# Will this change to a Trainium2 kernel pass its check?

The kernel runs 3 model parts in a row (gemma1b, dsv2, olmo1) on the 8 cores of one Trainium2 chip. It is written with Tile and Bass and kept as a source tree under src/, which a build step joins into one file. The check builds it, runs it in the instruction-level simulator with the race detector on, and compares the outputs with a reference. The source before the change passes.

## The change

~~~diff
--- a/src/common/consts.py
+++ b/src/common/consts.py
@@ -26,6 +26,8 @@
     "eps": (CONST + 7424, [128, 6], F32),
     "ones32": (CONST + 7456, [128, 1], F32),
     "weights2": (CONST + 7488, [128, 2], BF16),
+    **{f"prb{i}": (160000 + 32 * i, [16, 2], BF16) for i in range(7)},
+    "prbg": (CONST + 7520, [128, 8, 2], BF16),
     "cs1": (CONST + 5536, [128, 2, 48], BF16),
     "csq": (CONST + 5728, [128, 2, 192], BF16),
     "y0t": (CONST + 6528, [128, 9, 48], BF16),
--- a/src/common/exchange.py
+++ b/src/common/exchange.py
@@ -17,6 +17,17 @@
         self._send(i, mine, repeat=pattern)
     def scatter(self, i, mine, pattern="R p S n t -> S p R n t"):
         self._send(i, mine, rearrange=pattern)
+    def probe(self, base, mine, every):
+        tc, cc = self.tc, self.cc
+        for arm in tc.SwitchCoreId(engines=[mybir.EngineType.Pool], n=128):
+            rank = arm.logical % 8
+            if rank:
+                pid, rid, mask = _route(arm, 0)
+                cc.remote_dma(every[rank - 1][:16], mine, remote_sem=cc.sems[base + rank - 1], pid=pid, routing_id=rid, dma_engine_mask=mask)
+            else:
+                phys = [logical_to_physical_core_id(arm.logical + r, arm.node_id_4) for r in range(8)]
+                for r in range(1, 8):
+                    cc.wait_inc(cc.sems[base + r - 1], get_dma_mask_from_physical(phys[r], phys[0]).bit_count(), acquire=[every[r - 1][:16]], block_collective=True)
     def last_send(self):
         return self.cc.last_trigger
     def to_rank0(self, i, mine, place):
--- a/src/schedule.py
+++ b/src/schedule.py
@@ -92,6 +92,10 @@
     down0, down1 = g_layer.lower_loads(env, g)
     more = d_layer.attention_loads(env, d)
     stream.run(([more["w_kv"]], down0, down1, [more["w_q"]], [more["w_lift"]], more["w_o"]))
+    P = [getattr(env.c, f"prb{i}") for i in range(7)]
+    with Round(env.tc, [p[:] for p in P] + [env.c.prbg[:]]) as r:
+        r.gather(7, env.c.ones[:, 0:2], "R p t -> S p R t")
+        r.probe(0, d.wkv[:16, 0, 0:2], P)
     d_ffn.prepare(env, d.gate0, d.gate1, d.up0)
     d_keys.prepare(env, d)
     keys = d_layer.fold_kv(env, d, lambda i: range(3 * i - 12, 3 * i - 9) if i >= 4 else ())
~~~

## Review

The change adds tiles prb0 to prb6 and prbg, a probe method, and a Round in src/schedule.py. This look asks how src/common/exchange.py defines Round, gather, the semaphores and the entry and exit of the block.

~~~text
$ cat -n src/common/exchange.py | sed -n '1,80p'
1	from concourse import mybir
2	from concourse.libnrt import get_dma_mask_from_physical, logical_to_physical_core_id, PhysicalAddress
3	CHIP = [list(range(8))]
4	class Round:
5	    def __init__(self, tc, into):
6	        self.tc, self.into = tc, into
7	    def __enter__(self):
8	        self.ctx = self.tc.collective(replica_groups=CHIP, shared_outs=self.into, sems=len(self.into))
9	        self.cc = self.ctx.__enter__()
10	        return self
11	    def __exit__(self, *exc):
12	        return self.ctx.__exit__(*exc)
13	    def _send(self, i, mine, **how):
14	        count = self.cc.remote_dma_broadcast_einops(self.into[i], mine, remote_sem=self.cc.sems[i], **how)
15	        self.cc.wait_inc(self.cc.sems[i], count, acquire=[self.into[i]])
16	    def gather(self, i, mine, pattern="R p n t -> S p R n t"):
17	        self._send(i, mine, repeat=pattern)
18	    def scatter(self, i, mine, pattern="R p S n t -> S p R n t"):
19	        self._send(i, mine, rearrange=pattern)
20	    def last_send(self):
21	        return self.cc.last_trigger
22	    def to_rank0(self, i, mine, place):
23	        tc, cc, every = self.tc, self.cc, self.into[i]
24	        for arm in tc.SwitchCoreId(engines=[mybir.EngineType.Pool], n=128):
25	            rank = arm.logical % 8
26	            if rank:
27	                pid, rid, mask = _route(arm, 0)
28	                cc.remote_dma(place(rank), mine, remote_sem=cc.sems[i], pid=pid, routing_id=rid, dma_engine_mask=mask)
29	            else:
30	                phys = [logical_to_physical_core_id(arm.logical + r, arm.node_id_4) for r in range(8)]
31	                total = sum(get_dma_mask_from_physical(p, phys[0]).bit_count() for p in phys[1:])
32	                cc.wait_inc(cc.sems[i], total, acquire=[every])
33	def _route(arm, rank):
34	    phys = logical_to_physical_core_id(arm.logical - arm.logical % 8 + rank, arm.node_id_4)
35	    to = PhysicalAddress.from_phys(phys, node_id=arm.node_id_4)
36	    return to.pnc, to.rid, get_dma_mask_from_physical(int(arm) % 128, phys)
37	def on_rank0(tc, body):
38	    for arm in tc.SwitchCoreId(engines=[mybir.EngineType.SP], n=128):
39	        if arm.logical % 8 == 0:
40	            body()
~~~

Lines 4 to 19 of src/common/exchange.py leave the placement of the new tiles undecided. This look asks which addresses src/common/consts.py gives the constants, and what CONST is.

~~~text
$ cat -n src/common/consts.py | sed -n '1,80p'
1	import math
2	from concourse import mybir
3	from src.common.arena import BF16, CONST, F32
4	ALU, ACT = mybir.AluOpType, mybir.ActivationFunctionType
5	FAR = -1e30
6	D1, D2 = math.sqrt(1152.0), math.sqrt(2048.0)
7	GAINS = {
8	    "gemma1b_g_a": (0, 9, 1.0, 1.0), "gemma1b_g_a2": (9, 9, 1.0, D1), "gemma1b_g_m": (18, 9, 1.0, D1), "gemma1b_g_m2": (27, 9, 1.0, D1),
9	    "gemma1b_g_kn": (36, 2, 0.0, 16.0), "gemma1b_g_qn": (38, 2, 0.0, 1.0),
10	    "dsv2_g_a": (40, 16, 0.0, 1.0), "dsv2_g_m": (56, 16, 0.0, D2), "dsv2_g_c": (72, 4, 0.0, math.sqrt(512.0)), "olmo1_g_a": (76, 16, 0.0, D2),
11	}
12	LATER = 40
13	ROWS = 94
14	TABLE = {
15	    "ident": (CONST, [128, 128], BF16),
16	    "ones": (CONST + 256, [128, 128], BF16),
17	    "ident32": (CONST + 512, [128, 128], F32),
18	    "turn32": (CONST + 1024, [128, 128], BF16),
19	    "turn64": (CONST + 1280, [128, 128], BF16),
20	    "gain": (CONST + 1536, [128, ROWS], F32),
21	    "mask1": (CONST + 1920, [128, 2, 384], BF16),
22	    "mask2": (CONST + 3456, [128, 2, 256], BF16),
23	    "cos2": (CONST + 4480, [128, 256], BF16),
24	    "sin2": (CONST + 4992, [128, 256], BF16),
25	    "pos": (CONST + 5504, [128, 6], F32),
26	    "eps": (CONST + 7424, [128, 6], F32),
27	    "ones32": (CONST + 7456, [128, 1], F32),
28	    "weights2": (CONST + 7488, [128, 2], BF16),
29	    "cs1": (CONST + 5536, [128, 2, 48], BF16),
30	    "csq": (CONST + 5728, [128, 2, 192], BF16),
31	    "y0t": (CONST + 6528, [128, 9, 48], BF16),
32	}
33	EPS = [1152 * 1e-6, 256 * 1e-12, 2048 * 1e-6, 512 * 1e-12, 1e-6]
34	LOG_EXP, GELU, SILU = "natural_log_exp_and_others", "gelu_apprx_tanh_and_others", "silu_and_others"
35	def gain(c, name):
36	    first, rows, _, _ = GAINS[name]
37	    return c.gain[:, first : first + rows]
~~~

Exchange lines 4 to 11 show what Round does with the tiles passed to it. This look asks what src/schedule.py runs before and after the inserted Round.

~~~text
$ cat -n src/schedule.py | sed -n '60,139p'
60	    setup.identity(nc, env.lanes, env.c, t)
61	    with Round(tc, [g.kvall[:], g.ysums0[:], g.ysums1[:], g.hall0[:], g.hall1[:], g.hallc[:]]) as r:
62	        g_entry.own(env, g, t)
63	        setup.fill_gains(nc, env.lanes, env.arena, env.c, t)
64	        setup.fill_own(nc, env.lanes, env.arena, env.c, t)
65	        g_keys.run(env, g, t)
66	        r.gather(0, g.kvo[:])
67	        stream.sent(env.lanes)
68	        stream.gate()
69	        lifts = g_layer.lift_loads(env, g)
70	        stream.run(([wo], [lifts[0]], [lifts[1]]))
71	        setup.fill_queries(nc, env.lanes, env.arena, env.c, t)
72	        setup.mask(nc, env.lanes, env.c, t)
73	        g_queries.run(env, g)
74	        g_entry.residual(env, g)
75	        g_scores.run(env, g)
76	        setup.load_rest(nc, env.ins, env.c, t)
77	        g_mix.run(env, g)
78	        r.scatter(1, g.yhead0[:])
79	        r.scatter(2, g.yhead1[:])
80	        stream.sent(env.lanes)
81	        stream.gate()
82	        stream.batch(lifts[2])
83	        g_attn_out.run(env, g)
84	        r.gather(3, g.h20[:])
85	        r.gather(4, g.h21[:])
86	        stream.sent(env.lanes, [g.pause])
87	        r.gather(5, g.h2c[:])
88	        setup.fill_rest(nc, env.lanes, env.arena, env.c, t)
89	def gemma_ffn(env, g, d):
90	    stream = env.stream
91	    stream.gate()
92	    down0, down1 = g_layer.lower_loads(env, g)
93	    more = d_layer.attention_loads(env, d)
94	    stream.run(([more["w_kv"]], down0, down1, [more["w_q"]], [more["w_lift"]], more["w_o"]))
95	    d_ffn.prepare(env, d.gate0, d.gate1, d.up0)
96	    d_keys.prepare(env, d)
97	    keys = d_layer.fold_kv(env, d, lambda i: range(3 * i - 12, 3 * i - 9) if i >= 4 else ())
98	    queries = d_layer.fold_q(env, d, lambda i: (i - 2,) if 2 <= i < 8 else range(6, 9) if i == 8 else ())
99	    g_ffn.first(env, g, keys, queries)
100	def dsv2_attention(env, d, g, o):
101	    nc, tc, stream = env.nc, env.tc, env.stream
102	    lifts = d_layer.lift_loads(env, d)
103	    with Round(tc, [g.sumsa0[:], g.sumsa1[:], d.yall0[:], d.yall1[:], d.latall[:]]) as r:
104	        r.scatter(0, g.parta0[:])
105	        r.scatter(1, g.parta1[:])
106	        stream.sent(env.lanes)
107	        stream.gate()
108	        stream.batch(lifts[0])
109	        g_ffn.lift_piece(env, g, 0, 4)
110	        nc.scalar.preload_act_table_set(LOG_EXP)
111	        g_fold.run(env, g, False, d.y0a)
112	        r.gather(2, d.y0a[:, :FOLDED, :])
113	        r.gather(3, d.y0a[:, FOLDED:, :])
114	        d_latent.run(env, d)
115	        r.gather(4, d.lat[:])
116	        stream.sent(env.lanes, [g.pause])
117	        stream.gate()
118	        stream.run([load] for load in lifts[1:3])
119	        nc.scalar.preload_act_table_set(GELU)
120	        g_ffn.lift_piece(env, g, 4, 7, banks=(3, 4, 6))
121	        d_ffn.prepare(env, d.up1)
122	        d_ffn.prepare_lower(env, d)
123	        stream.batch(lifts[3])
124	        nc.scalar.preload_act_table_set(LOG_EXP)
125	        d_queries.squares(env, d)
126	        d_queries.products(env, d, 0)
127	        d_queries.products(env, d, 1)
128	        d_queries.turn(env, d)
129	        d_keys.rotary(env, d)
130	        d_keys.run(env, d)
131	    env.nc.gpsimd.tensor_copy(env.c.y0t[:, :, :OWN], d.y0a[:])
132	    d_scores.run(env, d)
133	def dsv2_out(env, d, g, o):
134	    stream = env.stream
135	    with Round(env.tc, [d.sumsx[:], d.sums0[:], d.sums1[:], d.hall2a[:], d.hall2b0[:], d.hall2b1[:], g.sumsb[:]]) as r:
136	        d_mix.start(env, d)
137	        r.scatter(0, d.partx[:])
138	        d_mix.products(env, d, 0)
139	        r.scatter(1, d.part0[:])
~~~

The table in src/common/consts.py gives addresses relative to CONST, while the probe tiles stand at 160000. This look asks how src/common/arena.py lays tiles out, what bounds it sets and whether overlaps are tracked.

~~~text
$ cat -n src/common/arena.py | sed -n '1,40p'
1	from types import SimpleNamespace
2	from concourse import mybir
3	BF16, F32 = mybir.dt.bfloat16, mybir.dt.float32
4	CONST, WORK, WEIGHT, END = 0, 7616, 61696, 212800
5	class Arena:
6	    def __init__(self, nc, stack):
7	        self.nc = nc
8	        self.base = -(-nc.sbuf_base // 64) * 64
9	        self.slab = stack.enter_context(nc.sbuf_tensor("arena", [128, END // 4], F32, align_bytes=64))
10	        assert nc.sbuf_base - self.base >= END, (nc.sbuf_base, self.base)
11	        self.banks = [stack.enter_context(nc.psum_tensor(f"bank{i}", [128, 512], F32)) for i in range(8)]
12	    def lay(self, prefix, table):
13	        out = {}
14	        for name, (at, shape, dtype) in table.items():
15	            size = 2 if dtype == BF16 else 4
16	            for n in shape[1:]:
17	                size *= n
18	            assert at % 32 == 0 and at + size <= END, (prefix, name, at, size)
19	            out[name] = self.nc.alloc_sbuf_tensor_at(f"{prefix}_{name}", shape, dtype, offset=self.base + at)
20	        return SimpleNamespace(**out)
21	def half(bank):
22	    return bank[:, :].bitcast(BF16)
~~~

The arena constants put the address 160000 inside the weights region, while prbg ends at 7520 plus 32, below WORK. Arena asserts a 32-byte alignment and END only and allocates at fixed offsets, so 160000 equals WEIGHT plus 98304 and may be taken. This look asks which tables in src/ give tiles addresses from WEIGHT or WORK.

~~~text
$ grep -rnE 'WEIGHT|\.lay\(' src
src/olmo1/plan.py:1:from src.common.arena import BF16, F32, WEIGHT as W, WORK as A
src/gemma1b/plan.py:1:from src.common.arena import BF16, CONST, F32, WEIGHT as W, WORK as A
src/schedule.py:39:    g = env.arena.lay("gemma", g_plan.TABLE)
src/schedule.py:40:    d = env.arena.lay("dsv2", d_plan.TABLE)
src/schedule.py:41:    o = env.arena.lay("olmo", o_plan.TABLE)
src/common/arena.py:4:CONST, WORK, WEIGHT, END = 0, 7616, 61696, 212800
src/common/setup.py:3:from src.common.arena import BF16, F32, WEIGHT, half
src/common/setup.py:7:AT = WEIGHT + 138752
src/common/setup.py:24:    t = arena.lay("setup", TEMPS)
src/common/env.py:11:        self.c = self.arena.lay("const", consts.TABLE)
src/dsv2/plan.py:1:from src.common.arena import BF16, CONST, F32, WEIGHT as W, WORK as A
~~~

The grep listed src/dsv2/plan.py as a table using the WEIGHT base. This look asks which dsv2 tiles lie over WEIGHT plus 98304, and where wkv lies.

~~~text
$ cat -n src/dsv2/plan.py | sed -n '1,80p'
1	from src.common.arena import BF16, CONST, F32, WEIGHT as W, WORK as A
2	TABLE = {
3	    "wkv": (W + 69312, [128, 16, 576], BF16),
4	    "wq": (W + 87744, [128, 16, 384], BF16),
5	    "wqr": (W + 100032, [128, 9, 128], BF16),
6	    "lift": (W + 104128, [128, 4, 512], BF16),
7	    "wo": (W + 108224, [128, 2, 2048], BF16),
8	    "gate0": (W + 116480, [128, 5568], BF16),
9	    "gate1": (W + 127616, [128, 5568], BF16),
10	    "up0": (W, [128, 5568], BF16),
11	    "up1": (W + 11136, [128, 5568], BF16),
12	    "down0": (W + 22272, [128, 6, 1024], BF16),
13	    "down1": (W + 34560, [128, 6, 1024], BF16),
14	    "wkr": (A + 25152, [128, 9, 128], BF16),
15	    "wtmp": (A + 39712, [128, 2, 576], F32),
16	    "y0a": (CONST + 5536, [128, 9, 32], BF16),
17	    "yall0": (W + 138752, [128, 8, 5, 32], BF16),
18	    "yall1": (W + 141312, [128, 8, 4, 32], BF16),
19	    "sqall": (W + 143360, [128, 9, 256], BF16),
20	    "rsq": (A + 53952, [128, 2], F32),
21	    "xga": (A + 13280, [128, 16, 6], F32),
22	    "xgb": (A + 13664, [128, 16, 26], F32),
23	    "sq": (A + 15328, [128, 9, 32], BF16),
24	    "sqa": (A + 15328, [128, 16, 6], BF16),
25	    "sqb": (A + 15520, [128, 16, 26], BF16),
26	    "lv": (A + 13280, [128, 4, 256], BF16),
27	    "rs": (A + 17376, [128, 32], F32),
28	    "lat": (A + 17504, [128, 5, 32], BF16),
29	    "latg": (A + 17824, [128, 4, 32], F32),
30	    "lsq": (A + 18336, [128, 4, 32], BF16),
31	    "lrs": (A + 18592, [128, 32], F32),
32	    "mixa": (A + 18720, [128, 2, 48], BF16),
33	    "mixb": (A + 18912, [128, 2, 208], BF16),
34	    "latall": (A + 29920, [128, 8, 5, 32], BF16),
35	    "q": (A + 32480, [128, 3, 256], BF16),
36	    "kn": (A + 34016, [128, 2, 256], BF16),
37	    "kr": (A + 16352, [128, 2, 256], BF16),
38	    "v": (A + 36064, [128, 2, 256], BF16),
39	    "t": (A + 47008, [128, 2, 256], F32),
40	    "kt": (A + 20736, [128, 2, 256], F32),
41	    "sm": (W + 146944, [128, 4, 256], F32),
42	    "st": (A + 53888, [128, 16], F32),
43	    "p": (W + 138752, [128, 4, 256], BF16),
44	    "inv": (W + 140800, [128, 2, 256], F32),
45	    "pt": (W + 144896, [128, 2, 2, 256], BF16),
46	    "partx": (A + 37088, [128, 8, 16, 6], BF16),
47	    "part0": (A + 38624, [128, 8, 8, 26], BF16),
48	    "part1": (A + 41952, [128, 8, 8, 26], BF16),
49	    "sumsx": (A + 22848, [128, 8, 16, 6], BF16),
50	    "sums0": (A + 24384, [128, 8, 8, 26], BF16),
51	    "sums1": (A + 27712, [128, 8, 8, 26], BF16),
52	    "x1": (A + 32480, [128, 16, 32], F32),
53	    "h2a": (A + 16352, [128, 16, 6], BF16),
54	    "h2b0": (A + 16544, [128, 8, 26], BF16),
55	    "h2b1": (A + 16960, [128, 8, 26], BF16),
56	    "hall2a": (A + 3328, [128, 8, 16, 6], BF16),
57	    "hall2b0": (A + 4864, [128, 8, 8, 26], BF16),
58	    "hall2b1": (A + 8192, [128, 8, 8, 26], BF16),
59	    "ha": (A + 17504, [128, 16, 48], BF16),
60	    "hb0": (A + 37088, [128, 8, 208], BF16),
61	    "hb1": (A + 40416, [128, 8, 208], BF16),
62	    "act": (A + 34560, [128, 3, 208], F32),
63	    "hida": (A + 19744, [128, 6, 48], BF16),
64	    "hidb": (A, [128, 6, 208], BF16),
65	    "parta": (A + 23232, [128, 8, 16, 6], BF16),
66	    "sumsa": (A + 24768, [128, 8, 16, 6], BF16),
67	    "partb0": (A + 37920, [128, 8, 8, 26], BF16),
68	    "partb1": (A + 41248, [128, 8, 8, 26], BF16),
69	    "sumsb0": (A + 44576, [128, 8, 8, 26], BF16),
70	    "sumsb1": (A + 47904, [128, 8, 8, 26], BF16),
71	    "y1t": (A + 51232, [128, 16, 32], BF16),
72	    "nat0": (A + 23232, [128, 1024], BF16),
73	    "nat1": (A + 20736, [128, 1024], BF16),
74	}
~~~

The plan shows dsv2 wq from W plus 87744 for 12288 bytes, to W plus 100032, and 160000 minus 61696 is 98304, so all seven probe tiles fall inside it. This look asks where wq and w_q are loaded and read.

~~~text
$ grep -rnE '\.wq\b|w_q|fold_q|wkv\b|prepare\(' src
src/olmo1/layer.py:9:        "qkv": [(m.wq, rows("w_q")), (m.wk, rows("w_k")), (m.wv, rows("w_v"))],
src/olmo1/scores.py:42:def prepare(env, m):
src/olmo1/token.py:5:    uses = [m.hall, m.wq, m.wk, m.wv, m.qk, m.turned, m.qr, m.vt, m.prod, c.turn64, c.gain, *b[:3]]
src/olmo1/token.py:8:        for i, w in enumerate((m.wq, m.wk, m.wv)):
src/main.py:8:        "gemma1b_w_q": (None, heads), "gemma1b_w_o": (heads, None),
src/main.py:10:        "dsv2_w_q": columns, "dsv2_w_lift": columns, "dsv2_w_o": rows,
src/main.py:12:        "olmo1_w_q": columns, "olmo1_w_k": columns, "olmo1_w_v": columns, "olmo1_w_o": columns,
src/gemma1b/queries.py:6:    uses = [m.xgq, m.sqq, m.wq, m.qprod, m.qraw, m.qsq, m.qt, m.rq, c.ones, c.gain, c.eps, c.csq, b[6], b[1], b[3]]
src/gemma1b/queries.py:12:                last = nc.tensor.matmul(bank[:, :Q], m.wq[:, k, 128 * part : 128 * part + 128], m.xgq[:, k, :], start=k == 0, stop=k == TILES - 1)
src/gemma1b/layer.py:7:    return (m.wk0, k[:, :EARLY, :]), (m.wk1, k[:, EARLY:, :]), (m.wq, runs("w_q")), (m.wv, runs("w_v")), (m.wo, rows(env, "w_o"))
src/schedule.py:94:    stream.run(([more["w_kv"]], down0, down1, [more["w_q"]], [more["w_lift"]], more["w_o"]))
src/schedule.py:95:    d_ffn.prepare(env, d.gate0, d.gate1, d.up0)
src/schedule.py:96:    d_keys.prepare(env, d)
src/schedule.py:98:    queries = d_layer.fold_q(env, d, lambda i: (i - 2,) if 2 <= i < 8 else range(6, 9) if i == 8 else ())
src/schedule.py:121:        d_ffn.prepare(env, d.up1)
src/schedule.py:191:        o_scores.prepare(env, o)
src/dsv2/latent.py:7:    uses = [m.y0a, m.sq, m.rs, m.wkv, m.wkr, m.lat, m.latg, m.lsq, m.lrs, c.ones, c.gain, c.eps, b[5], b[6], b[7]]
src/dsv2/latent.py:14:                w = m.wkv[:, k, 128 * n : 128 * n + 128] if n < L else m.wkr[:, k, :]
src/dsv2/queries.py:8:    with env.lanes.section("dsv2.queries", [y, m.wq, m.wqr, *b[:3]]) as s:
src/dsv2/queries.py:12:                w = m.wqr[:, k, :] if n == 2 else m.wq[:, k, 192 * n : 192 * n + 128]
src/dsv2/layer.py:7:    loads = {name: (w, rows(env, name)) for w, name in ((m.wkv, "w_kv"), (m.wq, "w_q"), (m.lift, "w_lift"))}
src/dsv2/layer.py:28:            _fold(env.nc, s, m, env.c, m.wkv, k, freed, [(m.wkv[:, k, :512], lambda ap: ap[:, :512]), rotary])
src/dsv2/layer.py:29:    return (m.wkv, m.wkr, m.wtmp, env.c.gain), work
src/dsv2/layer.py:30:def fold_q(env, m, tiles):
src/dsv2/layer.py:36:            _fold(env.nc, s, m, env.c, m.wq, k, freed, [(heads(m.wq[:, k, :])[:, :, :128], lambda ap: heads(ap)[:, :, :128]), rotary])
src/dsv2/layer.py:37:    return (m.wq, m.wqr, m.wtmp, env.c.gain), work
src/dsv2/plan.py:3:    "wkv": (W + 69312, [128, 16, 576], BF16),
src/dsv2/ffn.py:5:def prepare(env, *tensors):
src/dsv2/keys.py:19:def prepare(env, m):
~~~

The grep placed the wq load at line 7 and the folds at lines 28 to 37 of src/dsv2/layer.py. This look asks what fold_q reads and writes.

~~~text
$ cat -n src/dsv2/layer.py | sed -n '1,60p'
1	from src.common.consts import ACT, ALU, gain
2	from src.common.stream import pieces
3	from src.dsv2.config import GEMMA_TILES as G, TILES
4	def rows(env, name):
5	    return env.ins["dsv2_" + name].rearrange("(k p) n -> p k n", p=128)
6	def attention_loads(env, m):
7	    loads = {name: (w, rows(env, name)) for w, name in ((m.wkv, "w_kv"), (m.wq, "w_q"), (m.lift, "w_lift"))}
8	    loads["w_o"] = pieces(m.wo, rows(env, "w_o"), (1,))
9	    return loads
10	def _fold(nc, s, m, c, w, k, freed, parts):
11	    g = lambda k: gain(c, "dsv2_g_a")[:, k : k + 1]
12	    if k + G < TILES:
13	        term = m.wtmp[:, k % 2, : w.shape[2]]
14	        if k - 2 in freed:
15	            nc.scalar.wait_ge(s.dve.sem, freed[k - 2])
16	        nc.vector.wait_ge(s.act.sem, s.act.up(nc.scalar.activation(term, w[:, k + G, :], ACT.Copy, scale=g(k + G))))
17	    for to, columns in parts:
18	        if k + G < TILES:
19	            ins = nc.vector.scalar_tensor_tensor(to, columns(w[:, k, :]), g(k), columns(term), ALU.mult, ALU.add)
20	        else:
21	            ins = nc.vector.tensor_scalar(to, columns(w[:, k, :]), g(k), None, ALU.mult)
22	        freed[k] = s.dve.up(ins)
23	def fold_kv(env, m, tiles):
24	    freed = {}
25	    def work(s, i):
26	        for k in tiles(i):
27	            rotary = m.wkr[:, k, :].rearrange("p (r e) -> p r e", r=2), lambda ap: ap[:, 512:576].unsqueeze(1).to_broadcast([128, 2, 64])
28	            _fold(env.nc, s, m, env.c, m.wkv, k, freed, [(m.wkv[:, k, :512], lambda ap: ap[:, :512]), rotary])
29	    return (m.wkv, m.wkr, m.wtmp, env.c.gain), work
30	def fold_q(env, m, tiles):
31	    freed = {}
32	    heads = lambda ap: ap.rearrange("p (h e) -> p h e", h=2)
33	    def work(s, i):
34	        for k in tiles(i):
35	            rotary = heads(m.wqr[:, k, :]), lambda ap: heads(ap)[:, :, 128:192]
36	            _fold(env.nc, s, m, env.c, m.wq, k, freed, [(heads(m.wq[:, k, :])[:, :, :128], lambda ap: heads(ap)[:, :, :128]), rotary])
37	    return (m.wq, m.wqr, m.wtmp, env.c.gain), work
38	def lift_loads(env, m):
39	    out = []
40	    for name, tensors in (("w_gate", (m.gate0, m.gate1)), ("w_up", (m.up0, m.up1))):
41	        for i, t in enumerate(tensors):
42	            out.append((t, rows(env, name)[:, 8 * i : 8 * i + 8, :], t[:, : 8 * 684].rearrange("p (k n) -> p k n", k=8)))
43	    return out
44	def lower_loads(env, m):
45	    out = []
46	    for i, t in enumerate((m.down0, m.down1)):
47	        down = env.ins["dsv2_w_down"][:, 1024 * i : 1024 * i + 1024]
48	        out.append([(t, down[:640, :].rearrange("(k p) n -> p k n", p=128), t[:, :5, :]), (t, down[640:, :], t[:44, 5, :])])
49	    return out
~~~

The overlap of prb0 to prb6 with dsv2 wq makes it decisive how the simulator treats a read of bytes last written through another tensor. This look asks where the interpreter or the race detector ties a read to the tensor that wrote the bytes.

~~~text
$ grep -rnE 'check_uninitialized_reads|[Uu]ninitialized read|memory_owner|other tensor|different tensor|holds another' lib/concourse
(library or docs, not printed)
~~~

The grep pointed to lib/concourse/bass_interp_rust.pyi lines 453 to 465, whose comment says that unwritten bytes or bytes of another tensor raise by default. Lines 12 to 36 of src/dsv2/layer.py read the full wq row k plus G. This look asks how the owner of a byte is decided.

~~~text
$ cat -n lib/concourse/bass_interp_rust.pyi | sed -n '436,490p'
(library or docs, not printed)
~~~

The row fold at src/dsv2/layer.py line 16 is reached through g_ffn.first of src/schedule.py line 99. This look asks where g_ffn.first invokes the fold callables.

~~~text
$ grep -rnE 'keys|queries|work\(|def first|GEMMA_TILES =|TILES|section\(' src/gemma1b/ffn.py
3:from src.gemma1b.config import FIRST, HIDDEN_TILES, LATE, OWN, SPLIT, TILES
4:TILES_ROWS = [(i, rows) for i, (_, rows) in enumerate(HIDDEN_TILES)]
5:AT = [at for at, _ in HIDDEN_TILES]
6:ROWS = [rows for _, rows in HIDDEN_TILES]
9:        nc, s, banks, tiles, TILES,
22:def first(env, m, early, late):
26:    with env.lanes.section("gemma.ffn", uses) as s:
29:        ready = _lift(nc, s, m, b[0:6], TILES_ROWS, m.hida, moving, 8 * FIRST, SPLIT, lambda i: early[1](s, i))
32:        _lower(nc, s, m, b[3:7], range(TILES), m.hida, out, ready, 8 * FIRST, (SPLIT, m.parta0, m.parta1), lambda i: late[1](s, i))
35:    with lanes.section("gemma.lift", [m.hallc, m.gate, m.up0, m.up1, m.act, m.hidb, *b[: min(3, last - first)]]) as s:
36:        _lift(nc, s, m, b[0:3], TILES_ROWS[first:last], m.hidb, lambda k: m.hallc[:, :, k, :], 8 * (OWN - FIRST))
39:    with lanes.section("gemma.lower", [m.hidb, (m.down0, m.down1)[first // SPLIT], (m.down0, m.down1)[(last - 1) // SPLIT], m.partb, *b[3 : 3 + min(3, last - first)]]) as s:
~~~

The folds use G and TILES imported from src/dsv2/config.py at line 3 of src/dsv2/layer.py. This look asks the values of both constants, which decide the tile k that reads row 13 of wq.

~~~text
$ grep -rnE 'TILES|FOLDED' src/dsv2/config.py
1:WIDTH, TILES, OWN = 2048, 16, 32
3:FOLDED = 5
4:GEMMA_TILES = 9
6:LATENT_TILES = 4
~~~

The last looks showed GEMMA_TILES as 9 and TILES as 16, the fold callables invoked inside the section gemma.ffn, and a default shadow memory that raises on another tensor's bytes. The check is to show whether rank 0 stops at the fold of wq.

## Verdict

1. The change adds prb0 to prb6 at 160000 and above, prbg, and a Round after the weight stream in src/schedule.py. Peers write d.wkv values into the probe tiles of rank 0.
2. prbg: 7520 plus 32 is 7552, below WORK at 7616; weights2 ends at 7492. This point is closed.
3. Probe tiles: 160000 minus WEIGHT 61696 is 98304. dsv2 wq covers W plus 87744 to W plus 100032, so the tiles lie inside it. The offset into wq is 10560 bytes, or element 5280; with 384 per row this is row 13, column 288. Arena.lay asserts alignment and END, not overlap.
4. Before, the bytes loaded at schedule line 94 stayed wq's until the fold. Now rank 0 receives probe bytes between the load and the fold, and its wait acquires the tiles.
5. fold_q at k equal to 4 reads wq row 4 plus 9, that is 13, whole (src/dsv2/layer.py line 16). By default ShadowMemory raises when a read meets bytes that another tensor wrote last.
6. Deadlock: the gather is traced ahead of the probe's wait; peers need the entry and their own wkv load.
7. Semaphores: each probe slot has one sender; slot 7 serves the gather.
8. The overlap weighs most: bad read.

Forecast: bad read.

## The check

~~~text
tile_stack_gemma1b_dsv2_olmo1.py: 48 modules, 1997 lines
E   concourse.bass_interp.WorkerFailure: Worker process crashed during simulation: 1 (exit code 1)
E   Worker 1 raised RuntimeError: Attempt to read data for sbuf tensor timed_kernel/dsv2_wq_185 (id: 98) accessed memory that's potentially conflicting with
E     - timed_kernel/const_prb0_108 (debug: Some(OpDebugInfo(OpDebugInfoData { op_name: None, tensorizer_id: None, filename: Some("tile_stack_gemma1b_dsv2_olmo1.py"), lineno: Some(22), bass_funcname: Some("common_arena__Arena.lay"), kernel_name: Some("test_tile_stack_gemma1b_dsv2_olmo1:timed_kernel"), 
E     - timed_kernel/const_prb1_109 (debug: Some(OpDebugInfo(OpDebugInfoData { op_name: None, tensorizer_id: None, filename: Some("tile_stack_gemma1b_dsv2_olmo1.py"), lineno: Some(22), bass_funcname: Some("common_arena__Arena.lay"), kernel_name: Some("test_tile_stack_gemma1b_dsv2_olmo1:timed_kernel"), 
E     - timed_kernel/const_prb2_110 (debug: Some(OpDebugInfo(OpDebugInfoData { op_name: None, tensorizer_id: None, filename: Some("tile_stack_gemma1b_dsv2_olmo1.py"), lineno: Some(22), bass_funcname: Some("common_arena__Arena.lay"), kernel_name: Some("test_tile_stack_gemma1b_dsv2_olmo1:timed_kernel"), 
E     - timed_kernel/const_prb3_111 (debug: Some(OpDebugInfo(OpDebugInfoData { op_name: None, tensorizer_id: None, filename: Some("tile_stack_gemma1b_dsv2_olmo1.py"), lineno: Some(22), bass_funcname: Some("common_arena__Arena.lay"), kernel_name: Some("test_tile_stack_gemma1b_dsv2_olmo1:timed_kernel"), 
E     - timed_kernel/const_prb4_112 (debug: Some(OpDebugInfo(OpDebugInfoData { op_name: None, tensorizer_id: None, filename: Some("tile_stack_gemma1b_dsv2_olmo1.py"), lineno: Some(22), bass_funcname: Some("common_arena__Arena.lay"), kernel_name: Some("test_tile_stack_gemma1b_dsv2_olmo1:timed_kernel"), 
E     - timed_kernel/const_prb5_113 (debug: Some(OpDebugInfo(OpDebugInfoData { op_name: None, tensorizer_id: None, filename: Some("tile_stack_gemma1b_dsv2_olmo1.py"), lineno: Some(22), bass_funcname: Some("common_arena__Arena.lay"), kernel_name: Some("test_tile_stack_gemma1b_dsv2_olmo1:timed_kernel"), 
E    [len(self.mem_ids) = 216]
E   caused by RuntimeError: in instruction I-1397: OpDebugInfo(OpDebugInfoData { op_name: None, tensorizer_id: None, filename: Some("tile_stack_gemma1b_dsv2_olmo1.py"), lineno: Some(89), bass_funcname: Some("common_order__Engine.__getattr__.<locals>.call"), kernel_name: Some("test_tile_stack_gemma1b_dsv2_olmo1:timed_kernel"), 
1 failed
~~~

## Finding the cause

The run named dsv2_wq and const_prb0 to const_prb5, which fits row 13 of wq, since prb6 at element 5376 begins row 14. A new place must be free. This look asks where src/schedule.py loads the olmo1 weights and what else uses raw slab addresses.

~~~text
$ grep -rnE 'o_layer|o_plan|slab|AT\b|_loads\(|TEMPS' src
src/gemma1b/layer.py:4:def attention_loads(env, m):
src/gemma1b/layer.py:8:def lift_loads(env, m):
src/gemma1b/layer.py:11:def lower_loads(env, m):
src/gemma1b/ffn.py:5:AT = [at for at, _ in HIDDEN_TILES]
src/gemma1b/ffn.py:10:        lambda i, k: m.gate[:, k, AT[i] : AT[i] + ROWS[i]],
src/gemma1b/ffn.py:11:        lambda i, k: m.up0[:, k, AT[i] : AT[i] + ROWS[i]] if k < LATE else m.up1[:, k - LATE, AT[i] : AT[i] + ROWS[i]],
src/schedule.py:25:import src.olmo1.layer as o_layer
src/schedule.py:28:import src.olmo1.plan as o_plan
src/schedule.py:41:    o = env.arena.lay("olmo", o_plan.TABLE)
src/schedule.py:52:    wk0, wk1, wq, wv, wo = g_layer.attention_loads(env, g)
src/schedule.py:69:        lifts = g_layer.lift_loads(env, g)
src/schedule.py:92:    down0, down1 = g_layer.lower_loads(env, g)
src/schedule.py:93:    more = d_layer.attention_loads(env, d)
src/schedule.py:106:    lifts = d_layer.lift_loads(env, d)
src/schedule.py:160:    stream.run(d_layer.lower_loads(env, d))
src/schedule.py:161:    more = o_layer.loads(env, o)
src/schedule.py:179:        more = o_layer.loads(env, o)
src/common/arena.py:9:        self.slab = stack.enter_context(nc.sbuf_tensor("arena", [128, END // 4], F32, align_bytes=64))
src/common/setup.py:7:AT = WEIGHT + 138752
src/common/setup.py:8:TEMPS = {
src/common/setup.py:9:    "grow": (AT, [128, 128], BF16),
src/common/setup.py:10:    "norm": (AT + 11520, [128, 9], BF16),
src/common/setup.py:11:    "norm32": (AT + 11552, [128, 9], F32),
src/common/setup.py:12:    "key1": (AT + 256, [128, 8, 48], I32),
src/common/setup.py:13:    "diag": (AT + 1792, [128, 128], I32),
src/common/setup.py:14:    "late": (AT + 8448, [128, 2, 384], BF16),
src/common/setup.py:15:    "own": (AT + 3328, [128, 2, 128], BF16),
src/common/setup.py:16:    "query": (AT + 7424, [128, 2, 2, 128], BF16),
src/common/setup.py:17:    "turns": (AT + 3840, [128, 256], F32),
src/common/setup.py:18:    "grow2": (AT + 4864, [128, 128], BF16),
src/common/setup.py:19:    "key2": (AT + 5120, [128, 8, 32], I32),
src/common/setup.py:20:    "cs2": (AT + 6144, [128, 2, 2, 32], BF16),
src/common/setup.py:21:    "cs2r": (AT + 6400, [128, 2, 2, 4, 32], BF16),
src/common/setup.py:24:    t = arena.lay("setup", TEMPS)
src/dsv2/layer.py:6:def attention_loads(env, m):
src/dsv2/layer.py:38:def lift_loads(env, m):
src/dsv2/layer.py:44:def lower_loads(env, m):
~~~

By the plans, dsv2 wqr ends at W plus 102336 and lift starts at W plus 104128, so a gap lies between them. This look asks which temporaries src/common/setup.py puts in the weights region.

~~~text
$ cat -n src/common/setup.py | sed -n '1,40p'
1	import numpy as np
2	from concourse import bass, mybir
3	from src.common.arena import BF16, F32, WEIGHT, half
4	from src.common.consts import ALU, FAR, GAINS, LATER, ROWS
5	from src.common import tables
6	I32 = mybir.dt.int32
7	AT = WEIGHT + 138752
8	TEMPS = {
9	    "grow": (AT, [128, 128], BF16),
10	    "norm": (AT + 11520, [128, 9], BF16),
11	    "norm32": (AT + 11552, [128, 9], F32),
12	    "key1": (AT + 256, [128, 8, 48], I32),
13	    "diag": (AT + 1792, [128, 128], I32),
14	    "late": (AT + 8448, [128, 2, 384], BF16),
15	    "own": (AT + 3328, [128, 2, 128], BF16),
16	    "query": (AT + 7424, [128, 2, 2, 128], BF16),
17	    "turns": (AT + 3840, [128, 256], F32),
18	    "grow2": (AT + 4864, [128, 128], BF16),
19	    "key2": (AT + 5120, [128, 8, 32], I32),
20	    "cs2": (AT + 6144, [128, 2, 2, 32], BF16),
21	    "cs2r": (AT + 6400, [128, 2, 2, 4, 32], BF16),
22	}
23	def place(nc, arena):
24	    t = arena.lay("setup", TEMPS)
25	    t.tables = nc.inline_tensor(np.concatenate([tables.quarter_turn(32), tables.quarter_turn(64)], axis=1), "tables32")
26	    t.where = nc.inline_tensor(tables.positions(), "positions32")
27	    return t
28	def identity(nc, lanes, c, t):
29	    with lanes.section("setup.ident", [c.ident, c.ident32, t.diag, t.key1]) as s:
30	        nc.vector.wait_ge(s.pool.sem, s.pool.up(nc.gpsimd.iota(t.diag[:], [[1, 128]], base=0, channel_multiplier=-1)))
31	        s.dve.up(nc.vector.tensor_scalar(c.ident[:], t.diag[:], 0.0, None, ALU.is_equal))
32	        s.dve.up(nc.vector.tensor_scalar(c.ident32[:], t.diag[:], 0.0, None, ALU.is_equal))
33	        s.pool.up(nc.gpsimd.iota(t.key1[:], [[1, 8], [8, 48]], base=0, channel_multiplier=0))
34	def first_gains(ins, t):
35	    yield t.norm, ins["gemma1b_g_a"].rearrange("(p k) -> p k", k=9)
36	    for name, (first, rows, _, _) in GAINS.items():
37	        if 0 < first < LATER:
38	            yield t.grow, ins[name].rearrange("(r d) -> r d", d=128), t.grow[first - 9 : first - 9 + rows, :]
39	def own_angles(ins, t, pid):
40	    for i, name in enumerate(("cos", "sin")):
~~~

The gap after wqr also lies under olmo1 wq, which spans W plus 96000 to W plus 104192. This look asks whether src/schedule.py loads that tile only after the Round.

~~~text
$ cat -n src/schedule.py | sed -n '137,215p'
137	def dsv2_out(env, d, g, o):
138	    stream = env.stream
139	    with Round(env.tc, [d.sumsx[:], d.sums0[:], d.sums1[:], d.hall2a[:], d.hall2b0[:], d.hall2b1[:], g.sumsb[:]]) as r:
140	        d_mix.start(env, d)
141	        r.scatter(0, d.partx[:])
142	        d_mix.products(env, d, 0)
143	        r.scatter(1, d.part0[:])
144	        d_mix.products(env, d, 1)
145	        r.scatter(2, d.part1[:])
146	        g_ffn.lower_piece(env, g, 0, 4)
147	        d_attn_out.run(env, d, False)
148	        r.gather(3, d.h2a[:])
149	        g_ffn.lower_piece(env, g, 4, 9)
150	        r.scatter(6, g.partb[:])
151	        d_attn_out.run(env, d, True)
152	        r.gather(4, d.h2b0[:])
153	        r.gather(5, d.h2b1[:])
154	        stream.sent(env.lanes, [g.pause, g.pause, g.pause])
155	        env.nc.scalar.preload_act_table_set(SILU)
156	        d_ffn.lift(env, d)
157	def dsv2_ffn(env, d, g, o):
158	    stream = env.stream
159	    stream.gate()
160	    stream.run(d_layer.lower_loads(env, d))
161	    more = o_layer.loads(env, o)
162	    stream.run((more["k"][:2], more["k"][2:]))
163	    env.nc.scalar.preload_act_table_set(LOG_EXP)
164	    g_fold.start(env, g, True)
165	    d_ffn.pack_more(env, d)
166	    g_fold.finish(env, g, True, env.c.y0t)
167	    env.nc.scalar.preload_act_table_set(SILU)
168	    d_ffn.lift_piece(env, d, 0, 3, split=SPLIT)
169	    d_ffn.lower(env, d)
170	    g_output.rows(env, g)
171	def tail(env, g, d, o, outs):
172	    nc, tc = env.nc, env.tc
173	    y0, y1 = g_output.buffer(env), d_output.buffers(env)
174	    into = [d.sumsa[:], o.hall[:], o.mixall[:], d.sumsb0[:], d.sumsb1[:], o.res[:], y0[:], y1[0][:], y1[1][:], o.rows[:]]
175	    with Round(tc, into) as r:
176	        r.scatter(0, d.parta[:])
177	        env.stream.sent(env.lanes)
178	        env.stream.gate()
179	        more = o_layer.loads(env, o)
180	        env.stream.run((more["qkv"][:1], more["qkv"][1:]))
181	        g_output.own(env, g, y0)
182	        r.to_rank0(6, g.nat[:48, :], g_output.place(y0))
183	        d_ffn.lift_piece(env, d, 3, 6)
184	        nc.scalar.preload_act_table_set(LOG_EXP)
185	        d_fold.first(env, d)
186	        o_cache.run(env, o, 0)
187	        o_entry.start(env, o, d.y1t)
188	        o_cache.run(env, o, 1)
189	        o_entry.finish(env, o)
190	        r.gather(1, o.h[:])
191	        r.scatter(5, d.y1t[:, :, 0:6].rearrange("p (s n) t -> p s n t", s=8))
192	        env.stream.sent(env.lanes)
193	        env.stream.gate()
194	        env.stream.run((more["v"], more["wo"]))
195	        o_scores.prepare(env, o)
196	        o_cache.run(env, o, 2)
197	        o_cache.run(env, o, 3)
198	        d_ffn.lower_piece(env, d, 0, 9)
199	        o_token.run(env, o)
200	        r.scatter(3, d.partb0[:])
201	        d_ffn.lower_piece(env, d, 9, 14, o_scores.products(env, o, each=4))
202	        o_scores.weights(env, o)
203	        d_ffn.lower_piece(env, d, 14, 16)
204	        r.scatter(4, d.partb1[:])
205	        o_scores.flip(env, o)
206	        o_mix.run(env, o)
207	        r.gather(2, o.mix[:])
208	        on_rank0(tc, lambda: g_output.store(env, y0, outs[0], after=r.last_send()))
209	        d_fold.second(env, d, 0)
210	        d_output.rows(env, d, 0, y1, g_output.place)
211	        r.to_rank0(7, d.nat0[:32, :], g_output.place(y1[0]))
212	        on_rank0(tc, lambda: d_output.store(env, y1, 0, outs[1]))
213	        d_fold.second(env, d, 1)
214	        d_output.rows(env, d, 1, y1, g_output.place)
215	        r.to_rank0(8, d.nat1[:32, :], g_output.place(y1[1]))
~~~

The printed failure gave one instruction and one worker. This look asks whether check.log names further crashed workers or other errors that a moved tile would not cure.

~~~text
$ grep -rnE 'raised|Race|deadlock|conflicting|uninitialized|Error' check.log
17:RuntimeError: in instruction I-1397: OpDebugInfo(OpDebugInfoData { op_name: None, tensorizer_id: None, filename: Some("tile_stack_gemma1b_dsv2_olmo1.py"), lineno: Some(89), bass_funcname: Some("common_order__Engine.__getattr__.<locals>.call"), kernel_name: Some("test_tile_stack_gem
33:RuntimeError: Attempt to read data for sbuf tensor timed_kernel/dsv2_wq_185 (id: 98) accessed memory that's potentially conflicting with
55:E   Worker 1 raised RuntimeError: Attempt to read data for sbuf tensor timed_kernel/dsv2_wq_185 (id: 98) accessed memory that's potentially conflicting with
63:E   caused by RuntimeError: in instruction I-1397: OpDebugInfo(OpDebugInfoData { op_name: None, tensorizer_id: None, filename: Some("tile_stack_gemma1b_dsv2_olmo1.py"), lineno: Some(89), bass_funcname: Some("common_order__Engine.__getattr__.<locals>.call"), kernel_name: Some("test_
~~~

The output names one worker and one tensor, and schedule line 180 loads olmo1 wq after the Round. The gap from W plus 102336 to W plus 104128 is free of dsv2, gemma1b and setup tiles. Does the kernel pass with the probe tiles there?

The message names a read of dsv2_wq whose bytes were last written through const_prb0 to const_prb5, on worker 1, core 0. The address 160000 in src/common/consts.py is WEIGHT 61696 plus 98304, while wq in src/dsv2/plan.py spans W plus 87744 to W plus 100032. The load at schedule line 94 fills wq; the probe then lets the peers write on rank 0; fold_q next reads the whole of row 13 for k equal to 4 (src/dsv2/layer.py line 16). Rows are 768 bytes, and prb0 to prb5 begin in row 13, prb6 in row 14. The new table line with 160000 sets it off. Address 164032 is W plus 102336, where wqr ends; 224 bytes from there stay below lift at W plus 104128.

~~~diff
--- a/src/common/consts.py
+++ b/src/common/consts.py
@@ -26,7 +26,7 @@
     "eps": (CONST + 7424, [128, 6], F32),
     "ones32": (CONST + 7456, [128, 1], F32),
     "weights2": (CONST + 7488, [128, 2], BF16),
-    **{f"prb{i}": (160000 + 32 * i, [16, 2], BF16) for i in range(7)},
+    **{f"prb{i}": (164032 + 32 * i, [16, 2], BF16) for i in range(7)},
     "prbg": (CONST + 7520, [128, 8, 2], BF16),
     "cs1": (CONST + 5536, [128, 2, 48], BF16),
     "csq": (CONST + 5728, [128, 2, 192], BF16),
~~~

The kernel likely passes: the probe tiles no longer share bytes with dsv2 wq, wqr or lift, and olmo1 wq, which covers the gap, is loaded later at schedule line 180. A remaining risk is an order that the bad read had hidden.

~~~text
tile_stack_gemma1b_dsv2_olmo1.py: 48 modules, 1997 lines
Relative error of output 0 in the simulator: 5.159e-03
Relative error of output 1 in the simulator: 6.776e-03
Relative error of output 2 in the simulator: 7.658e-03
1 passed
~~~

## Why

The probe tiles prb0 to prb6 in src/common/consts.py began at 160000, which is WEIGHT 61696 plus 98304, inside dsv2 wq (W plus 87744 to W plus 100032 in src/dsv2/plan.py). In src/schedule.py the load of wq is traced before the probe, and fold_q is handed to g_ffn.first after it. On core 0 the peers' bytes thus replaced part of row 13, which _fold reads whole for k equal to 4 (src/dsv2/layer.py line 16). The first run stopped on worker 1, reading dsv2_wq where bytes were last written through const_prb0 to const_prb5; moving the tiles to 164032, the sole edit, made the check pass. Pattern of these runs: the read of dsv2 wq failed when other tiles on its bytes were written between its load and the fold, and held with no such write between the two.

Read before the verdict: src/common/exchange.py:1-80, src/common/consts.py:1-80, src/schedule.py:60-139, src/common/arena.py:1-40, src/dsv2/plan.py:1-80, src/dsv2/layer.py:1-60, lib/concourse/bass_interp_rust.pyi:436-490.
